# Will this change to a Trainium2 kernel pass its check?

The kernel runs 3 model parts in a row (vith, stable3, phimoe) on the 8 cores of one Trainium2 chip. It is written with Tile and Bass and kept as a source tree under src/, which a build step joins into one file. The check builds it, runs it in the instruction-level simulator with the race detector on, and compares the outputs with a reference. The source before the change passes.

## The change

~~~diff
--- a/src/common/sections.py
+++ b/src/common/sections.py
@@ -4,12 +4,12 @@
         "qkT P w_o w_up w_down own b_o b_down xo got mix mT h2 h2T x1 all2 h2r hid0 hid1 part0 part1 part2 inbox y0 n1 nT row3 "
         "bcol rows4 angles raw3 w3 tmp3 alln hn w_o3 gates gates_f chosen chosen_b count route pick pick_g back gates_all "
         "chosen_all w_gate0 w_gate1 w_gate1b w_upm cs sn P3a0 P3a1 P3b0 P3b1 part3 qkT3 qk3 v3 mix3 inbox3 mT3 rot turn "
-        "w_dn_b backs0 backs1 "
+        "w_dn_b backs "
     ).split(),
     "second": (
         "eye low lowT sel colf eps st mv rcp y0 row3 rows4 w3 hn w_o3 pick w_gate0 w_gate1 w_gate1b w_upm cs sn P3a0 P3a1 "
-        "P3b0 P3b1 part3 y1 qkT3 qk3 v3 mix3 inbox3 mT3 rot turn w_dn_b w_dn_a h hall y1b hid_rows sg hid4 hxT yx backs0 "
-        "backs1 res inbox4 y2 "
+        "P3b0 P3b1 part3 y1 qkT3 qk3 v3 mix3 inbox3 mT3 rot turn w_dn_b w_dn_a h hall y1b hid_rows sg hid4 hxT yx backs "
+        "res inbox4 y2 "
     ).split(),
 }
 def tiles(k, name):
--- a/src/phimoe/finish.py
+++ b/src/phimoe/finish.py
@@ -12,12 +12,12 @@
     s, T, pe, dve = k.s, k.t, k.pe, k.dve
     out = k.pd[d % 2][:, 0, :256]
     if i == 0:
-        pe.wait_ge(s.r_b, 2 * GAIN)
+        pe.wait_ge(s.r_b, GAIN)
         pe.wait_ge(s.r_m, GAIN)
         dve.wait_ge(s.r_res, GAIN)
     pe.wait_ge(s.d_free, max(d - 1, 0))
     for r in range(8):
-        op = pe.matmul(out, (T.backs0, T.backs1)[i][:, r, :], T.inbox4[:, r, :], start=r == 0, stop=r == 7)
+        op = pe.matmul(out, T.backs[:, r, i * 128 : i * 128 + 128], T.inbox4[:, r, :], start=r == 0, stop=r == 7)
     op.then_inc(s.d_full, 1)
     dve.wait_ge(s.d_full, d + 1)
     dve.tensor_tensor(T.y2[:, i], out, T.res[:, i], OP.add).then_inc(s.d_free, 1)
--- a/src/phimoe/plan.py
+++ b/src/phimoe/plan.py
@@ -25,9 +25,8 @@
     "sg": (48128, (128, 448), F32, 8, 8),
     "hid4": (29696, (128, 4, 128), BF, 8, 8),
     "hxT": (25600, (128, 16, 128), BF, 8, 8),
-    "yx": (53504, (128, 2048), BF, 8, 9),
-    "backs0": (50944, (128, 8, 128), BF, 6, 9),
-    "backs1": (162816, (128, 8, 128), BF, 6, 9),
+    "yx": (55040, (128, 2048), BF, 8, 9),
+    "backs": (50944, (128, 8, 256), BF, 6, 9),
     "inbox4": (200576, (128, 8, 256), BF, 8, 9),
     "res": (198528, (128, 2, 256), BF, 7, 9),
     "y2": (199552, (128, 2, 256), BF, 8, 9),
--- a/src/phimoe/route.py
+++ b/src/phimoe/route.py
@@ -50,9 +50,7 @@
     dve.tensor_copy(T.back[:], flipped(k.pd[d % 2])).then_inc(s.d_free, 1)
     return d + 1
 def send(k):
-    T = k.t
-    for i, backs in enumerate((T.backs0, T.backs1)):
-        push(k, backs[:], T.back[:, i * 128 : i * 128 + 128], k.s.r_b, k.s.t_y, repeat="R p n -> S p R n")
+    push(k, k.t.backs[:], k.t.back[:], k.s.r_b, k.s.t_y, repeat="R p n -> S p R n")
 def flipped(slot):
     return slot[:, 0, :128].bitcast(BF)
 def flip_back(k, slot):
--- a/src/schedule.py
+++ b/src/schedule.py
@@ -8,7 +8,7 @@
 def settle(k):
     s, pool = k.s, k.pool
     vith_sends = (s.t_mix, 2), (s.t_h2, 3), (s.t_n, 2), (s.t_p0, 2), (s.t_p1, 2), (s.t_p2, 2)
-    other_sends = (s.t_q0, 4), (s.t_q1, 4), (s.t_h, 1), (s.t_m, 1), (s.t_y, 9), (s.t_cr, 3), (s.hello, 1)
+    other_sends = (s.t_q0, 4), (s.t_q1, 4), (s.t_h, 1), (s.t_m, 1), (s.t_y, 8), (s.t_cr, 3), (s.hello, 1)
     for sem, n in vith_sends + other_sends:
         pool.wait_ge(sem, SENT * n)
 def store(k, out, src):
--- a/src/stable3/plan.py
+++ b/src/stable3/plan.py
@@ -11,7 +11,7 @@
     "alln": (190336, (128, 2, 8, 10, 32), BF, 4, 6),
     "hn": (200576, (128, 10, 512), BF, 4, 7),
     "w_o3": (16384, (128, 3, 2560), BF, 5, 7),
-    "P3a0": (53504, (128, 2, 384), BF, 5, 7),
+    "P3a0": (162816, (128, 2, 384), BF, 5, 7),
     "P3a1": (55040, (128, 2, 384), BF, 5, 7),
     "P3b0": (56576, (128, 2, 512), BF, 5, 7),
     "P3b1": (186496, (128, 2, 512), BF, 6, 7),
--- a/src/vith/plan.py
+++ b/src/vith/plan.py
@@ -14,7 +14,7 @@
     "P": (16384, (128, 2, 6, 768), BF, 1, 1),
     "w_o": (75776, (128, 10, 1280), BF, 0, 2),
     "w_up": (139776, (128, 10, 640), BF, 0, 4),
-    "w_down": (152576, (128, 5, 1280), BF, 0, 5),
+    "w_down": (152576, (128, 5, 1280), BF, 0, 4),
     "own": (165376, (96, 1280), BF, 0, 2),
     "b_o": (205696, (96, 1280), BF, 0, 2),
     "b_down": (208256, (96, 1280), BF, 0, 3),
@@ -27,7 +27,7 @@
     "x1": (178816, (96, 1280), F32, 2, 6),
     "all2": (16384, (128, 3, 8, 10, 2, 16), BF, 2, 4),
     "h2r": (183936, (128, 2, 1280), BF, 2, 3),
-    "hid0": (50944, (128, 5, 256), BF, 3, 5),
+    "hid0": (50944, (128, 5, 256), BF, 3, 4),
     "hid1": (53504, (128, 5, 256), BF, 3, 4),
     "part0": (56064, (128, 1280), BF, 3, 4),
     "part1": (58624, (128, 1280), BF, 3, 6),
~~~

## Review

The change merges two tiles backs0 and backs1 into one tile backs, moves P3a0 and yx, shortens w_down and hid0, and lowers a count in settle. In what order does src/schedule.py issue sections, sends and marks, and what does settle wait for?

~~~text
$ cat -n src/schedule.py | sed -n '1,50p'
1	from src.common.exchange import PAIR_GAIN, SENT
2	from src.common.sections import finished, marked
3	from src.common.types import BF
4	from src.phimoe import further
5	from src.phimoe import order as phimoe
6	from src.stable3 import order as stable3
7	from src.vith import order as vith
8	def settle(k):
9	    s, pool = k.s, k.pool
10	    vith_sends = (s.t_mix, 2), (s.t_h2, 3), (s.t_n, 2), (s.t_p0, 2), (s.t_p1, 2), (s.t_p2, 2)
11	    other_sends = (s.t_q0, 4), (s.t_q1, 4), (s.t_h, 1), (s.t_m, 1), (s.t_y, 9), (s.t_cr, 3), (s.hello, 1)
12	    for sem, n in vith_sends + other_sends:
13	        pool.wait_ge(sem, SENT * n)
14	def store(k, out, src):
15	    k.nc.sync.dma_start(out=out, in_=src, cond=k.pid == 0)
16	def store_rows(k, out, rows, c):
17	    store(k, *(x.rearrange("(a b c) n -> b a (c n)", b=16, c=c) for x in (out, rows[:, :])))
18	def run(k):
19	    tc, nc, s, outs = k.tc, k.nc, k.s, k.outs
20	    y0 = nc.dram_tensor("y0_all", [768, 1280], BF, addr_space="Shared")
21	    y1 = [nc.dram_tensor(f"y1_{g}", [256, 2560], BF, addr_space="Shared") for g in range(2)]
22	    y2 = [nc.dram_tensor(f"y2_{i}", [128, 2048], BF, addr_space="Shared") for i in range(2)]
23	    done = {(s.r_y00, PAIR_GAIN): [y0[:, :]], (s.r_y01, PAIR_GAIN): [y0[:, :]]}
24	    with tc.tile_critical(name="first", done=done):
25	        a, d = vith.front(k)
26	        a, d = vith.attention(k, a, d)
27	        a, d = vith.owner(k, a, d)
28	        a, d = vith.mlp_groups(k, a, d)
29	        a, d = stable3.first(k, a, d, y0)
30	        done |= marked(k, "first")
31	    store_rows(k, outs[0], y0, 4)
32	    tc.no_sync_barrier()
33	    done = {(s.r_y10, PAIR_GAIN): [y1[0][:, :]], (s.r_y11, PAIR_GAIN): [y1[1][:, :]]}
34	    done |= {(s.r_y20, PAIR_GAIN): [y2[0][:, :]], (s.r_y21, PAIR_GAIN): [y2[1][:, :]]}
35	    with tc.tile_critical(name="second", done=done):
36	        a, d = stable3.second(k, a, d, y1[0])
37	        k.sp.wait_ge(s.t_q1, 4 * SENT)
38	        a, d = phimoe.first_pass(k, a, d, y1[1])
39	        a, d = phimoe.output(k, a, d, y2)
40	        settle(k)
41	        done |= finished(k, "second", a, d)
42	    for g in range(2):
43	        store_rows(k, outs[1][256 * g : 256 * g + 256, :], y1[g], 2)
44	    for i in range(2):
45	        store_rows(k, outs[2][128 * i : 128 * i + 128, :], y2[i], 2)
46	    (count,) = nc.values_load_multi_w_load_instructions(
47	        k.t.count[0:1, 0:1], min_val=0, max_val=256, skip_runtime_bounds_check_because="a count of 256 tokens", bass_reorder=False
48	    )[1]
49	    further.passes(k, count, y2, outs[2])
50	    k.close.close()
~~~

The diff moves yx and backs in src/phimoe/plan.py. Which tiles of that plan lie near those bytes, and through which steps?

~~~text
$ cat -n src/phimoe/plan.py | sed -n '1,44p'
1	from concourse import mybir
2	from src.common.types import BF, F32
3	from src.phimoe.config import PIECES
4	TENSORS = {
5	    "gates": (8352, (128, 2, 2), BF, 0, 8),
6	    "gates_all": (8896, (128, 2, 16), BF, 0, 8),
7	    "chosen_all": (8960, (128, 2, 16), BF, 4, 8),
8	    "gates_f": (11808, (128, 4), F32, 4, 8),
9	    "chosen": (11840, (128, 4), F32, 4, 8),
10	    "chosen_b": (11872, (128, 4), BF, 4, 8),
11	    "count": (11904, (128, 1), mybir.dt.int32, 4, 8),
12	    "route": (11936, (128, 72), F32, 4, 8),
13	    "pick": (12224, (128, 2, 128), BF, 4, 8),
14	    "pick_g": (12736, (128, 2, 128), BF, 4, 8),
15	    "back": (13248, (128, 256), BF, 4, 8),
16	    "w_gate0": (75776, (128, 16, 448), BF, 3, 8),
17	    "w_gate1": (90112, (128, 12, 448), BF, 3, 8),
18	    "w_gate1b": (100864, (128, 4, 448), BF, 4, 8),
19	    "w_upm": (104448, (128, 2, 16, 448), BF, 4, 8),
20	    "w_dn_b": (62720, (128, 3, 2048), BF, 7, 8),
21	    "w_dn_a": (31744, (128, 4, 2048), BF, 8, 8),
22	    "h": (58624, (64, 2048), BF, 7, 7),
23	    "hall": (190336, (128, 2, 2048), BF, 7, 8),
24	    "hid_rows": (4768, (128, 512), BF, 8, 8),
25	    "sg": (48128, (128, 448), F32, 8, 8),
26	    "hid4": (29696, (128, 4, 128), BF, 8, 8),
27	    "hxT": (25600, (128, 16, 128), BF, 8, 8),
28	    "yx": (53504, (128, 2048), BF, 8, 9),
29	    "backs0": (50944, (128, 8, 128), BF, 6, 9),
30	    "backs1": (162816, (128, 8, 128), BF, 6, 9),
31	    "inbox4": (200576, (128, 8, 256), BF, 8, 9),
32	    "res": (198528, (128, 2, 256), BF, 7, 9),
33	    "y2": (199552, (128, 2, 256), BF, 8, 9),
34	    "part4": (133120, (128, 2, 2048), BF, 8, 9),
35	    "yx2": (141312, (128, 2048), BF, 8, 9),
36	    "extra": (145408, (128, 2048), BF, 8, 9),
37	    "back2": (149504, (128, 256), BF, 8, 9),
38	}
39	EARLY = ["g_p", "b_p", "gates", "gates_all"]
40	FIRST = [f"gate0{i}" for i in range(PIECES)] + [f"gate1{i}" for i in range(PIECES - 2)]
41	MIDDLE = [f"gate1{i}" for i in range(PIECES - 2, PIECES)] + [f"up{x}{i}" for i in range(2) for x in range(2)]
42	MIDDLE_B = [f"up{x}{i}" for i in range(2, PIECES) for x in range(2)]
43	LATE_B = [f"dn1{j}" for j in range(3)]
44	LATE_A = [f"dn0{j}{h}" for j in range(3) for h in range(2)] + ["dn03", "dn13"]
~~~

Open hazards: P3a0 over w_down, backs over hid0 and hid1, yx over P3a1, P3b0 and h, remote writes into backs, and the counts r_b and t_y. Which lines use these tiles and counts?

~~~text
$ grep -rnE 'backs|r_b\b|t_y\b|T\.back|t\.back|w_down|\bhid0|\bhid1|P3a|P3b|\byx|T\.h\b|t\.h\b' src
src/main.py:10:    spec |= {"vith_w_down": rows, "stable3_w_o": rows}
src/stable3/plan.py:14:    "P3a0": (53504, (128, 2, 384), BF, 5, 7),
src/stable3/plan.py:15:    "P3a1": (55040, (128, 2, 384), BF, 5, 7),
src/stable3/plan.py:16:    "P3b0": (56576, (128, 2, 512), BF, 5, 7),
src/stable3/plan.py:17:    "P3b1": (186496, (128, 2, 512), BF, 6, 7),
src/stable3/finish.py:23:    push(k, dst, k.t.y1[32:64, :], k.s.r_y10, k.s.t_y, repeat="R (i p) n -> S i R p n", sizes={"i": 2})
src/stable3/finish.py:27:    push(k, dst, k.t.y1b[64:96, :], k.s.r_y11, k.s.t_y, repeat="R (i p) n -> S i R p n", sizes={"i": 2})
src/stable3/attend.py:9:    return ((T.P3a0, T.P3a1), (T.P3b0, T.P3b1))[i % 2][b]
src/schedule.py:11:    other_sends = (s.t_q0, 4), (s.t_q1, 4), (s.t_h, 1), (s.t_m, 1), (s.t_y, 9), (s.t_cr, 3), (s.hello, 1)
src/common/sections.py:4:        "qkT P w_o w_up w_down own b_o b_down xo got mix mT h2 h2T x1 all2 h2r hid0 hid1 part0 part1 part2 inbox y0 n1 nT row3 "
src/common/sections.py:6:        "chosen_all w_gate0 w_gate1 w_gate1b w_upm cs sn P3a0 P3a1 P3b0 P3b1 part3 qkT3 qk3 v3 mix3 inbox3 mT3 rot turn "
src/common/sections.py:7:        "w_dn_b backs0 backs1 "
src/common/sections.py:10:        "eye low lowT sel colf eps st mv rcp y0 row3 rows4 w3 hn w_o3 pick w_gate0 w_gate1 w_gate1b w_upm cs sn P3a0 P3a1 "
src/common/sections.py:11:        "P3b0 P3b1 part3 y1 qkT3 qk3 v3 mix3 inbox3 mT3 rot turn w_dn_b w_dn_a h hall y1b hid_rows sg hid4 hxT yx backs0 "
src/common/sections.py:12:        "backs1 res inbox4 y2 "
src/common/sems.py:16:    "r_n1", "r_n2", "r_h", "r_b", "r_res",
src/common/sems.py:18:    "t_mix", "t_h2", "t_n", "t_h", "t_y", "t_cr",
src/vith/mlp.py:8:    return (k.t.hid0, k.t.hid1)[g % 2]
src/vith/mlp.py:32:    pe.wait_ge(s.ld[N["w_down"] % 16], 16 * (N["w_down"] // 16 + 1))
src/vith/mlp.py:44:                op = pe.matmul(ps[:, h, :320], hidden(k, g)[:, f, i * 128 : i * 128 + 128], T.w_down[:, f, lo : lo + 320], start=f == 0, stop=f == HID - 1)
src/vith/plan.py:17:    "w_down": (152576, (128, 5, 1280), BF, 0, 5),
src/vith/plan.py:30:    "hid0": (50944, (128, 5, 256), BF, 3, 5),
src/vith/plan.py:31:    "hid1": (53504, (128, 5, 256), BF, 3, 4),
src/vith/plan.py:43:THIRD = ["w_up", "w_down"]
src/vith/finish.py:21:    push(k, dst, src, (k.s.r_y00, k.s.r_y01)[u > 0], k.s.t_y, repeat="R (i p) n -> S i R p n", sizes={"i": 2 * groups})
src/vith/load.py:50:    load(k, "w_down", k.t.w_down[:], k.ins["vith_w_down"].rearrange("(p j) n -> p j n", p=128))
src/phimoe/experts.py:56:        yield slot[:, u, :], T.back2[:, i * 128 : i * 128 + 128], T.yx2[:, lo : lo + 512], True, True
src/phimoe/experts.py:110:        (eng.copy if eng is k.act else eng.tensor_copy)(k.t.yx[:, c * 512 : c * 512 + 512], slot[:, 0, :]).then_inc(free, 1)
src/phimoe/norm.py:12:    norm.center(k, n, k.t.y1[ROWS, :2048], ROWS, k.t.h[ROWS, :])
src/phimoe/norm.py:14:    push(k, k.t.hall[:], k.t.h[ROWS, :], k.s.r_h, k.s.t_h, repeat="R (i p) n -> S (R p) i n", sizes={"i": 2})
src/phimoe/route.py:50:    dve.tensor_copy(T.back[:], flipped(k.pd[d % 2])).then_inc(s.d_free, 1)
src/phimoe/route.py:54:    for i, backs in enumerate((T.backs0, T.backs1)):
src/phimoe/route.py:55:        push(k, backs[:], T.back[:, i * 128 : i * 128 + 128], k.s.r_b, k.s.t_y, repeat="R p n -> S p R n")
src/phimoe/plan.py:28:    "yx": (53504, (128, 2048), BF, 8, 9),
src/phimoe/plan.py:29:    "backs0": (50944, (128, 8, 128), BF, 6, 9),
src/phimoe/plan.py:30:    "backs1": (162816, (128, 8, 128), BF, 6, 9),
src/phimoe/plan.py:35:    "yx2": (141312, (128, 2048), BF, 8, 9),
src/phimoe/further.py:11:    k.dve.tensor_copy(T.back2[:], route.flipped(pd[1]))
src/phimoe/further.py:24:        k.dve.tensor_copy(T.yx2[:, c * 512 : c * 512 + 512], slot[:, 0, :])
src/phimoe/finish.py:6:    push(k, k.t.res[:], k.t.y1[ROWS, :2048], k.s.r_res, k.s.t_y, rearrange="R (i p) (S n) -> S (R p) i n", sizes={"i": 2, "S": 8})
(46 lines in all)
~~~

The phases of the plan do not show the real order. At which place do lines 73 to 106 of src/stable3/order.py issue route.send, and what stands between it and the pair work?

~~~text
$ cat -n src/stable3/order.py | sed -n '73,106p'
73	def first(k, a, d, y0):
74	    def second_rows(a, d):
75	        d = vith_order.fold(k, 1, d)
76	        vith_finish.norm_group(k, 8, 1, d)
77	        return a, d
78	    def second_columns(a, d):
79	        return a, vith_finish.flip_group(k, 8, 1, d)
80	    def third_rows(a, d):
81	        return a, vith_order.fold(k, 2, d)
82	    a, d = pair(k, 0, a, d, v=second_rows, values=second_columns, last=third_rows)
83	    phimoe_load.late_b(k, d)
84	    k.pool.wait_ge(k.s.d_free, d)
85	    for u, n in ((1, 2), (0, 1)):
86	        vith_finish.send_rows(k, y0, u, n)
87	    route.send(k)
88	    return a, d
89	def second(k, a, d, y1):
90	    rows = []
91	    def fold(a, d):
92	        a = finish.fold_rows(k, 0, len(rows), a)
93	        rows.append(a)
94	        if len(rows) == 2:
95	            finish.give_credit(k, a)
96	            phimoe_finish.send_input(k, a)
97	        return a, d
98	    def norm(a, d):
99	        phimoe_norm.root(k, 9, rows)
100	        return a, d
101	    def send(a, d):
102	        phimoe_norm.send(k, 9)
103	        return a, d
104	    a, d = pair(k, 2, a, d, qk=fold, scores=fold, weights=norm, values=send)
105	    finish.send_first(k, y1, rows[1])
106	    return a, d
~~~

The grep printed 40 of 46 lines and stopped inside src/phimoe/finish.py. Which reads, waits and sends does the whole of that file hold?

~~~text
$ cat -n src/phimoe/finish.py | sed -n '1,28p'
1	from src.common.exchange import GAIN, push
2	from src.common.types import OP
3	from src.phimoe.config import ROWS
4	def send_input(k, after_a):
5	    k.pool.wait_ge(k.s.a_free, after_a)
6	    push(k, k.t.res[:], k.t.y1[ROWS, :2048], k.s.r_res, k.s.t_y, rearrange="R (i p) (S n) -> S (R p) i n", sizes={"i": 2, "S": 8})
7	def send_experts(k, after_a, after_d):
8	    k.pool.wait_ge(k.s.a_free, after_a)
9	    k.pool.wait_ge(k.s.d_free, after_d)
10	    push(k, k.t.inbox4[:], k.t.yx[:], k.s.r_m, k.s.t_m, rearrange="R p (S n) -> S p R n", sizes={"S": 8})
11	def combine(k, i, d):
12	    s, T, pe, dve = k.s, k.t, k.pe, k.dve
13	    out = k.pd[d % 2][:, 0, :256]
14	    if i == 0:
15	        pe.wait_ge(s.r_b, 2 * GAIN)
16	        pe.wait_ge(s.r_m, GAIN)
17	        dve.wait_ge(s.r_res, GAIN)
18	    pe.wait_ge(s.d_free, max(d - 1, 0))
19	    for r in range(8):
20	        op = pe.matmul(out, (T.backs0, T.backs1)[i][:, r, :], T.inbox4[:, r, :], start=r == 0, stop=r == 7)
21	    op.then_inc(s.d_full, 1)
22	    dve.wait_ge(s.d_full, d + 1)
23	    dve.tensor_tensor(T.y2[:, i], out, T.res[:, i], OP.add).then_inc(s.d_free, 1)
24	    return d + 1
25	def send_output(k, i, after_d, y2):
26	    k.pool.wait_ge(k.s.d_free, after_d)
27	    dst = y2[i][:, :].rearrange("p (r n) -> p r n", r=8)
28	    push(k, dst, k.t.y2[:, i], (k.s.r_y20, k.s.r_y21)[i], k.s.t_y, repeat="R p n -> S p R n")
~~~

The chooser of P3a0 is src/stable3/attend.py line 9. Where does that file write and read it, and after what waits on the PE?

~~~text
$ cat -n src/stable3/attend.py | sed -n '1,39p'
1	from src.common.flip import blocks
2	from src.common.softmax import exp_scores, lift, multiply, neg_max, weigh
3	from src.common.types import AX
4	from src.stable3.config import HEADS
5	def tile(x, h, i):
6	    return x[:, h, i * 128 : i * 128 + 128]
7	def weights_of(k, i, b):
8	    T = k.t
9	    return ((T.P3a0, T.P3a1), (T.P3b0, T.P3b1))[i % 2][b]
10	def row_max(k, i, b, d, after_a):
11	    T, ps, n = k.t, k.pd[d % 2], (i + 1) * 128
12	    k.pe.wait_ge(k.s.a_free, after_a)
13	    pieces = []
14	    for x in range(2):
15	        h = 2 * b + x
16	        pieces.append((ps[:, x, :n], tile(T.qkT3, h, i), T.qkT3[:, HEADS + h, :n], True, False))
17	        pieces.append((ps[:, x, n - 128 : n], T.eye[:], T.low[:], False, True))
18	    return neg_max(k, d, pieces, ps[:, :, :n], T.qk3[:, i, 2 * b : 2 * b + 2, 80], AX.X)
19	def lift_tile(k, i, d, scored):
20	    T, flat = k.t, blocks(k.pd[d % 2], 4, 128)
21	    return lift(k, d, max(scored, d - 1), flat, [T.qk3[:, i, h, :] for h in range(HEADS)], flat, T.qkT3[:, :HEADS, i * 128 : i * 128 + 128])
22	def weights(k, i, b, a, after_d):
23	    T, ps, n = k.t, k.pa[a % 2], (i + 1) * 128
24	    k.pe.wait_ge(k.s.d_free, after_d)
25	    pieces = []
26	    for x in range(2):
27	        h = 2 * b + x
28	        for j in range(i + 1):
29	            pieces.append((ps[:, x, j * 128 : j * 128 + 128], tile(T.qkT3, HEADS + h, j), tile(T.qkT3, h, i), True, j < i))
30	        pieces.append((ps[:, x, n - 128 : n], T.eye[:], T.lowT[:], False, True))
31	    return exp_scores(k, a, pieces, [(weights_of(k, i, b)[:, :, :n], ps[:, :, :n])])
32	def values(k, i, d, after_a):
33	    s, T, pe = k.s, k.t, k.pe
34	    sums = k.pd[d % 2][:, 0, :324].rearrange("p (h e) -> p h e", e=81)
35	    pe.wait_ge(s.a_free, after_a)
36	    pe.wait_ge(s.d_free, max(d - 1, 0))
37	    pieces = [(sums[:, h, :], tile(weights_of(k, i, h // 2), h % 2, j), T.v3[:, j, h, :], j == 0, j == i) for h in range(HEADS) for j in range(i + 1)]
38	    multiply(k, pieces).then_inc(s.d_full, 1)
39	    return weigh(k, d, 4 + i, sums, 4, T.mix3[:, i, :320].rearrange("p (h e) -> p h e", e=80))
~~~

The grep showed w_down read by the PE at src/vith/mlp.py line 44. The order of the MLP groups against the first pair of stable3 decides w_down. How does src/vith/order.py interleave them?

~~~text
$ cat -n src/vith/order.py | sed -n '115,192p'
115	            if n == 0 and j == 1:
116	                a = value_rows(5, a)
117	        held = a
118	    warm.keep_d(k, d, k.t.qkT[:, 0, :512], 5)
119	    d = attend.values(k, 3, d, held)
120	    return a, d
121	def owner(k, a, d):
122	    out_proj.send_mix(k, 1, d)
123	    warm.keep_d(k, d, k.t.qkT[:, 0, :512], 8)
124	    weights.combine(k, 0)
125	    a, d = out_proj.flip_mix(k, a, d)
126	    warm.keep_d(k, d, k.t.qkT[:, 0, :512], 2)
127	    after = a, d
128	    for j in range(1, 4):
129	        weights.combine(k, j)
130	    for cols in (slice(0, 640), slice(640, 960), slice(960, 1280)):
131	        d = out_proj.project(k, cols, d, *after)
132	        last = norm2.part(k, 6, cols, d)
133	    phimoe_load.first(k, d)
134	    norm2.rows(k, 6, last)
135	    norm2.send_first(k, 6)
136	    a = weights.bias(k, a)
137	    a, d = norm2.columns(k, 6, a, d)
138	    norm2.send(k, a, d)
139	    norm2.add_bias(k, 6)
140	    some = k.t.raw3[:, 0, 0].rearrange("p j c -> p (j c)")[:, :512]
141	    warm.keep_d(k, d, some, 12)
142	    warm.table(k, FN.Gelu_apprx_tanh)
143	    for j in range(4, 6):
144	        weights.combine(k, j)
145	    a, d = norm2.first_columns(k, a, d)
146	    k.pe.wait_ge(k.s.a_free, a - 1)
147	    for _ in range(3):
148	        k.pe.matmul(k.pa[a % 2][:, 0, :], k.t.eye[:], some, start=True, stop=True)
149	    return a, d
150	def fold(k, g, d):
151	    d = finish.fold_group(k, g, d)
152	    finish.give_credit(k, g, d)
153	    return d
154	def mlp_groups(k, a, d):
155	    for f in range(HID):
156	        a = mlp.up(k, 0, GROUPS[0], f, a, d)
157	    weights.combine(k, 6)
158	    phimoe_load.middle(k, a)
159	    held = a
160	    for i in range(2):
161	        a, d = mlp.down(k, 0, i, a, d, held)
162	        mlp.send(k, 0, i, a, d)
163	    for f in range(HID):
164	        a = mlp.up(k, 1, GROUPS[1], f, a, d)
165	        if f % 2 == 0:
166	            weights.combine(k, 7 + f // 2)
167	    held = a
168	    sends = []
169	    for i in range(2):
170	        a, d = mlp.down(k, 1, i, a, d, held, None if i else lambda d: fold(k, 0, d))
171	        if i == 0:
172	            finish.norm_group(k, 7, 0, d)
173	        sends.append((i, a, d))
174	    for f in range(HID):
175	        a = mlp.up(k, 2, GROUPS[2], f, a, d)
176	        if f == 0:
177	            d = finish.flip_group(k, 7, 0, d)
178	            for i, *held in sends:
179	                mlp.send(k, 1, i, *held)
180	            route.choose(k, d)
181	        if f == 2:
182	            d = route.places(k, d)
183	    stable3_load.late(k, a)
184	    phimoe_load.middle_b(k)
185	    qkv3.order_tokens(k, 0)
186	    qkv3.prepare(k, a)
187	    d = route.first_pass(k, d)
188	    held = a
189	    for i in range(2):
190	        a, d = mlp.down(k, 2, i, a, d, held)
191	        mlp.send(k, 2, i, a, d)
192	    return a, d
~~~

Lines 154 to 192 of src/vith/order.py put the PE reads of w_down before stable3.first in src/schedule.py line 29. The new yx, 55040 to 59136, covers the first 512 bytes of h at 58624, which src/phimoe/norm.py line 14 sends. Which lines wait for t_h, r_h or t_m?

~~~text
$ grep -rnE '\bt_h\b|\br_h\b|\bt_m\b|\br_m\b|\bcr[0-9]\b|ROWS' src
src/stable3/finish.py:19:    credit(k, k.s.cr2)
src/stable3/out_proj.py:42:        k.pool.wait_ge(s.cr2, GAIN)
src/schedule.py:11:    other_sends = (s.t_q0, 4), (s.t_q1, 4), (s.t_h, 1), (s.t_m, 1), (s.t_y, 9), (s.t_cr, 3), (s.hello, 1)
src/common/sems.py:15:    "r_in0", "r_in1", "r_in2", "r_in3", "r_m",
src/common/sems.py:16:    "r_n1", "r_n2", "r_h", "r_b", "r_res",
src/common/sems.py:18:    "t_mix", "t_h2", "t_n", "t_h", "t_y", "t_cr",
src/common/sems.py:19:    "t_p0", "t_p1", "t_p2", "t_q0", "t_q1", "t_m",
src/common/sems.py:20:    "cr0", "cr2", "hello",
src/vith/norm2.py:8:ROWS = slice(0, 96)
src/vith/norm2.py:11:    return norm.part(k, n, k.t.x1[:], ROWS, 1280, range(cols.start // 320, cols.stop // 320))
src/vith/norm2.py:13:    norm.root(k, n, ROWS, last)
src/vith/norm2.py:14:    norm.center(k, n, k.t.x1[:], ROWS, k.t.h2[:])
src/vith/norm2.py:25:    flip(k, halves[0], T.h2[:], ROWS, range(4), 10).then_inc(s.a_full, 1)
src/vith/norm2.py:27:    flip(k, halves[1], T.h2[:], ROWS, range(4, 10), 10).then_inc(s.d_full, 1)
src/vith/mlp.py:56:        k.pool.wait_ge(s.cr0, GAIN)
src/vith/finish.py:17:        credit(k, k.s.cr0)
src/vith/out_proj.py:5:ROWS = slice(0, 96)
src/vith/out_proj.py:23:    flip(k, halves[0], src, ROWS, range(5), 10).then_inc(s.a_full, 1)
src/vith/out_proj.py:25:    flip(k, halves[1], src, ROWS, range(5, 10), 10).then_inc(s.d_full, 1)
src/vith/out_proj.py:41:            op = pe.matmul(ps[ROWS, u, :320], T.mT[:, j, :], T.w_o[:, j, lo : lo + 320], start=j == 0, stop=j == 9)
src/vith/out_proj.py:46:    k.dve.tensor_tensor(x1, ps[ROWS, :n, :320], xo, OP.add).then_inc(s.d_free, 1)
src/vith/embed.py:5:ROWS = slice(0, 128)
src/vith/embed.py:10:        last = norm.part(k, t, k.t.xs[:, t], ROWS, 1280, quarters)
src/vith/embed.py:11:    norm.root(k, t, ROWS, last)
src/vith/embed.py:14:    norm.center(k, t, k.t.xs[:, t], ROWS, k.t.xn[:, t % 2])
src/vith/embed.py:21:        op = flip(k, blocks(slot[:, u : u + 1], 5, 128), k.t.xn[:, t % 2], ROWS, range(5 * u, 5 * u + 5), 10)
src/phimoe/experts.py:65:    k.pe.wait_ge(s.r_h, GAIN)
src/phimoe/norm.py:3:from src.phimoe.config import ROWS
src/phimoe/norm.py:7:        last = norm.part(k, n, k.t.y1[ROWS, :2048], ROWS, 2048, [c])
src/phimoe/norm.py:8:    norm.root(k, n, ROWS, last)
src/phimoe/norm.py:12:    norm.center(k, n, k.t.y1[ROWS, :2048], ROWS, k.t.h[ROWS, :])
src/phimoe/norm.py:14:    push(k, k.t.hall[:], k.t.h[ROWS, :], k.s.r_h, k.s.t_h, repeat="R (i p) n -> S (R p) i n", sizes={"i": 2})
src/phimoe/config.py:5:ROWS = slice(32, 64)
src/phimoe/finish.py:3:from src.phimoe.config import ROWS
src/phimoe/finish.py:6:    push(k, k.t.res[:], k.t.y1[ROWS, :2048], k.s.r_res, k.s.t_y, rearrange="R (i p) (S n) -> S (R p) i n", sizes={"i": 2, "S": 8})
src/phimoe/finish.py:10:    push(k, k.t.inbox4[:], k.t.yx[:], k.s.r_m, k.s.t_m, rearrange="R p (S n) -> S p R n", sizes={"S": 8})
src/phimoe/finish.py:16:        pe.wait_ge(s.r_m, GAIN)
~~~

The grep shows t_h waited for in src/schedule.py line 11 alone, at the end; src/phimoe/experts.py line 65 waits for r_h. The open hazard is the DMA read of h against the write of yx columns 1792 to 2047. In what order does src/phimoe/order.py run first_pass and output?

~~~text
$ cat -n src/phimoe/order.py | sed -n '1,24p'
1	from src.common import warm
2	from src.phimoe import experts, finish
3	from src.stable3 import finish as stable3_finish
4	def first_pass(k, a, d, y1b):
5	    experts.clear(k)
6	    a, d = experts.gather(k, a, d)
7	    a = experts.gates(k, a, d)
8	    d = experts.hidden(k, d, a)
9	    warm.keep_d(k, d, some(k), 3)
10	    d = experts.units(k, d)
11	    for h in range(2):
12	        a = stable3_finish.fold_rows(k, 1, h, a)
13	    stable3_finish.send_second(k, y1b, a)
14	    a, d = experts.down(k, a, d)
15	    finish.send_experts(k, a, d)
16	    return a, d
17	def some(k):
18	    return k.t.w_upm[:, 0].rearrange("p b n -> p (b n)")[:, :512]
19	def output(k, a, d, y2):
20	    warm.keep_d(k, d, some(k), 23)
21	    for i in range(2):
22	        d = finish.combine(k, i, d)
23	        finish.send_output(k, i, d, y2)
24	    return a, d
~~~

The writer of yx is at src/phimoe/experts.py line 110. Which waits stand in the lines before it, and between which engines does that file choose?

~~~text
$ cat -n src/phimoe/experts.py | sed -n '1,80p'
1	from src.common.consts import col
2	from src.common.exchange import GAIN
3	from src.common.flip import blocks
4	from src.common.softmax import multiply
5	from src.common.stream import N
6	from src.common.types import FN, OP
7	from src.phimoe.config import UNITS
8	def gather_pieces(k, slot, q):
9	    T = k.t
10	    for j in range(4):
11	        for i in range(2):
12	            yield slot[:, 0, j * 128 : j * 128 + 128], T.hall[:, i, 4 * q + j :: 16], T.pick[:, i, :], i == 0, i == 1
13	def gathered(k, eng, slot, q):
14	    for j in range(4):
15	        b, ps = 4 * q + j, slot[:, 0, j * 128 : j * 128 + 128]
16	        if eng is k.act:
17	            op = eng.activation(k.t.hxT[:, b, :], ps, FN.Identity, scale=col(k, "g_p", b), bias=col(k, "b_p", b))
18	        else:
19	            op = eng.tensor_scalar(k.t.hxT[:, b, :], ps, col(k, "g_p", b), col(k, "b_p", b), OP.mult, OP.add)
20	    return op
21	def block(k, n, x, b):
22	    T = k.t
23	    if n == "up":
24	        return T.w_upm[:, x, b]
25	    if x == 0:
26	        return T.w_gate0[:, b]
27	    if isinstance(b, slice):
28	        return T.w_gate1[:, b] if b.start < 12 else T.w_gate1b[:, b.start - 12 : b.stop - 12]
29	    return T.w_gate1[:, b] if b < 12 else T.w_gate1b[:, b - 12]
30	def unit_pieces(k, slot, n, blocks=range(16)):
31	    for b in blocks:
32	        for x in range(2):
33	            rows = slice(64 * x, 64 * x + 64)
34	            yield slot[rows, 0, :UNITS], k.t.hxT[:, b, rows], block(k, n, x, b), b == 0, b == 15
35	def flip_units(k, slot):
36	    out = blocks(slot, 5, 128)
37	    for j, lo in enumerate((0, 128, 256, 384, 320)):
38	        op = k.pe.transpose(out[:, j, :], k.t.hid_rows[:, lo : lo + 128], k.t.eye[:])
39	    return op
40	def flipped_units(k, copy, slot):
41	    out = blocks(slot, 5, 128)
42	    copy(k.t.hid4[:, :3], out[:, :3])
43	    copy(k.t.hid4[:, 3, :64], out[:, 3, :64])
44	    return copy(k.t.hid4[64:, 3, 64:], out[64:, 4, 64:])
45	def down_pieces(k, slot, c):
46	    T = k.t
47	    cols = slice(c * 512, c * 512 + 512)
48	    for j in range(4):
49	        for x in range(2):
50	            w = T.w_dn_b[:, j, cols] if x and j < 3 else T.w_dn_a[:, j, cols]
51	            yield slot[64 * x : 64 * x + 64, 0, :], T.hid4[:, j, 64 * x : 64 * x + 64], w, j == 0, j == 3
52	def back_pieces(k, slot, i, c):
53	    T = k.t
54	    for u in range(2):
55	        lo = c * 1024 + u * 512
56	        yield slot[:, u, :], T.back2[:, i * 128 : i * 128 + 128], T.yx2[:, lo : lo + 512], True, True
57	def landed(k, last):
58	    for n in range(N[last] - 7, N[last] + 1):
59	        k.pe.wait_ge(k.s.ld[n % 16], 16 * (n // 16 + 1))
60	def ring(k, q, a, d):
61	    s = k.s
62	    return ((k.act, s.a_free, s.a_full, a, k.pa[a % 2]), (k.dve, s.d_free, s.d_full, d, k.pd[d % 2]))[q % 2]
63	def gather(k, a, d):
64	    s = k.s
65	    k.pe.wait_ge(s.r_h, GAIN)
66	    for q in range(4):
67	        eng, free, full, n, slot = ring(k, q, a, d)
68	        k.pe.wait_ge(free, max(n - 1, 0))
69	        multiply(k, gather_pieces(k, slot, q)).then_inc(full, 1)
70	        eng.wait_ge(full, n + 1)
71	        gathered(k, eng, slot, q).then_inc(free, 1)
72	        a, d = a + (q % 2 == 0), d + q % 2
73	    return a, d
74	def clear(k):
75	    k.dve.memset(k.t.hid_rows[:, UNITS:], 0.0)
76	    k.dve.memset(k.t.hid4[:64, 3, 64:], 0.0)
77	def gates(k, a, d):
78	    s, T, pe, act, slot = k.s, k.t, k.pe, k.act, k.pa[a % 2]
79	    landed(k, "up17")
80	    for q, (free, n) in enumerate(((s.a_free, a - 1), (s.d_free, d - 1), (s.a_free, a), (s.d_free, d))):
~~~

Of src/phimoe/experts.py lines 81 to 112 only the copy at line 110 was printed. Which waits stand before the copy to yx, and does the DVE or ACT write chunk 3?

~~~text
$ cat -n src/phimoe/experts.py | sed -n '78,112p'
78	    s, T, pe, act, slot = k.s, k.t, k.pe, k.act, k.pa[a % 2]
79	    landed(k, "up17")
80	    for q, (free, n) in enumerate(((s.a_free, a - 1), (s.d_free, d - 1), (s.a_free, a), (s.d_free, d))):
81	        pe.wait_ge(free, n)
82	        op = multiply(k, unit_pieces(k, slot, "gate", range(4 * q, 4 * q + 4)))
83	    op.then_inc(s.a_full, 1)
84	    act.wait_ge(s.a_full, a + 1)
85	    act.activation(T.sg[:], slot[:, 0, :UNITS], FN.Silu).then_inc(s.a_free, 1)
86	    return a + 1
87	def hidden(k, d, after_a):
88	    s, T, pe, dve = k.s, k.t, k.pe, k.dve
89	    pe.wait_ge(s.d_free, max(d - 1, 0))
90	    multiply(k, unit_pieces(k, k.pd[d % 2], "up")).then_inc(s.d_full, 1)
91	    dve.wait_ge(s.a_free, after_a)
92	    dve.wait_ge(s.d_full, d + 1)
93	    dve.tensor_tensor(T.hid_rows[:, :UNITS], T.sg[:], k.pd[d % 2][:, 0, :UNITS], OP.mult).then_inc(s.d_free, 1)
94	    return d + 1
95	def units(k, d):
96	    s = k.s
97	    k.pe.wait_ge(s.d_free, d)
98	    flip_units(k, k.pd[d % 2]).then_inc(s.d_full, 1)
99	    k.dve.wait_ge(s.d_full, d + 1)
100	    flipped_units(k, k.dve.tensor_copy, k.pd[d % 2]).then_inc(s.d_free, 1)
101	    return d + 1
102	def down(k, a, d):
103	    landed(k, "dn13")
104	    k.pe.wait_ge(k.s.d_free, d)
105	    for c in range(4):
106	        eng, free, full, n, slot = ring(k, c + 1, a, d)
107	        k.pe.wait_ge(free, max(n - 1, 0))
108	        multiply(k, down_pieces(k, slot, c)).then_inc(full, 1)
109	        eng.wait_ge(full, n + 1)
110	        (eng.copy if eng is k.act else eng.tensor_copy)(k.t.yx[:, c * 512 : c * 512 + 512], slot[:, 0, :]).then_inc(free, 1)
111	        a, d = a + c % 2, d + (c % 2 == 0)
112	    return a, d
~~~

Writer of yx chunk 3 is ACT (ring with q = 4) after PE work, with no wait on t_h in down. Does the check report a race between the send of h and the write of yx?

## Verdict

1. The change joins backs0 and backs1 into backs (50944 to 55040), moves P3a0 to 162816 and yx to 55040, and sends one push for two.
2. Counts: t_y drops to 8, made of two sends of y0 rows, one of backs, one of res, two of y1 and two of y2. combine waits for r_b at GAIN, matching one push. No count hazard was found.
3. P3a0 lies on w_down. The last PE read, down(2, 1) in src/vith/order.py line 190, precedes the scores on the PE, whose a_full the exp likely awaits. Closed but for exp_scores, which was not read.
4. backs lies on hid0 and hid1. A peer sends it after the fold of group 2, which likely needs this core's part sent after down. fold_group was not read, so this is slightly open.
5. yx now ends at 59136, while h starts at 58624, and its rows 32 to 63 are sent. ACT writes columns 1792 to 2047 over bytes that the push in src/phimoe/norm.py line 14 reads. The old yx ended at 57600, clear of h.
6. gather waits for r_h, which shows that data reached this core, not that its own send to seven others was read. t_h is awaited in settle alone, after the write.
7. Ring order might prove the read; this is open, yet the race weighs most and likely fires.

Forecast: data race.

## The check

~~~text
tile_stack_vith_stable3_phimoe.py: 45 modules, 1782 lines
E   concourse.bass_interp.WorkerRaceCondition: Worker process crashed during simulation: 1 (exit code 1), 3 (exit code 1), 5 (exit code 1), 6 (exit code 1), 7 (exit code 1), 8 (exit code 1)
E   Worker 1 raised bass_rust.RaceCondition: Single-core race (core 0)
E   WRITE(timed_kernel/yx_194) without proper synchronization with prior op READ(timed_kernel/h_188) that updates t_h to 16, but this WRITE only waited on t_h >= 0. The prior op reads the source of core 0's remote-DMA group 24: 8 of 8 directions arrived; core 0 semaphore 134: arrival value 2, this WRITE is ordered after 16; core 6 semaphore 134: arrival value 8, this WRITE is ordered after 0; core 5 semaphore 134: arrival value 8, this WRITE is ordered after 0; core 4 semaphore 134: arrival value 10, this WRITE is ordered after 0; core 2 semaphore 134: arrival value 8, this WRITE is ordered after 0; core 1 semaphore 134: arrival value 10, this WRITE is ordered after 0; core 3 semaphore 134: arrival value 10, this WRITE is ordered after 0; core 7 semaphore 134: arrival value 10, this WRITE is ordered after 0 (semaphore values counted in increments since the start of the program).
E   Prior Instruction I-2821 :  PL RemoteDMABroadcastHostgenTriggerAnt wait:S[n_xn]>=10 out=[dt.bfloat16@timed_kernel/hall_189_set:[[4096, 128], [1, 4096]]] in=[dt.bfloat16@timed_kernel/h_188_set+65536:[[2048, 32], [1, 2048]]] contiguous_bytes=4096 remote_sem=134 remote_sem_name=r_h local_sem_update=SyncUpdate(sync_type='semaphore', id=146, ant_name='t_h', update_mode='sem-add-imm', update_value=16, update_reg=None) src_stride_d=0 src_stride_i=4194304 src_stride_j=262144 dst_stride_s=4194304 dst_stride_i=4096 dst_stride_j=262144 dim_i=2 dim_j=16 dst_shared=False cce=0 cce_dtype=0 replica_group_size=8 port_peer_only=False  layer=timed_kernel
E   Current Instruction I-3262 : ACT TensorCopy wait:S[a_full]>=104 out=[dt.bfloat16@timed_kernel/yx_194_set+1536:[[2048, 128], [1, 512]]] in=[dt.float32@pa1_set:[[1024, 128], [1, 512]]]  update:S[a_free]++1 layer=timed_kernel
E   Prior READ AP: PhysicalAccessPattern(ap=[[2048, 16], [32768, 2], [1, 2048]], offset=65536, dtype=dt.bfloat16, dynamic_ap_info=None, memref='timed_kernel/h_188', memsetref='timed_kernel/h_188_set', shape_register=None, bass_ap=None)
E   Current WRITE AP: PhysicalAccessPattern(ap=[[2048, 128], [1, 512]], offset=1536, dtype=dt.bfloat16, dynamic_ap_info=None, memref='timed_kernel/yx_194', memsetref='timed_kernel/yx_194_set', shape_register=None, bass_ap=None)
E   Shadow view of prior READ:1742
E   Shadow view of current WRITE:2052
E   Prior Instruction Traceback:
E     File "test_sim_stack_vith_stable3_phimoe.py", line 1161, in test_tile_stack_vith_stable3_phimoe
E       _rtest()
E     File "test_sim_stack_vith_stable3_phimoe.py", line 867, in test_tile_stack_vith_stable3_phimoe
E       _ret = tile_stack_vith_stable3_phimoe_kernel(tc, ins, outs)
E     File "src/main.py:13, in tile_stack_vith_stable3_phimoe_kernel
E       schedule__run(common_kernel__open_kernel(tc, ins, outs))
E     File "src/schedule.py:36, in schedule__run
E       a, d = stable3_order__second(k, a, d, y1[0])
E     File "src/stable3/order.py:104, in stable3_order__second
E       a, d = stable3_order__pair(k, 2, a, d, qk=fold, scores=fold, weights=norm, values=send)
E     File "src/stable3/order.py:52, in stable3_order__pair
E       a, d = also("values", a, d)
E     File "src/stable3/order.py:28, in also
E       return extra[place](a, d) if place in extra else (a, d)
E     File "src/stable3/order.py:102, in send
E       phimoe_norm__send(k, 9)
E     File "src/phimoe/norm.py:14, in phimoe_norm__send
E       common_exchange__push(k, k.t.hall[:], k.t.h[phimoe_config__ROWS, :], k.s.r_h, k.s.t_h, repeat="R (i p) n -> S (R p) i n", sizes={"i": 2})
E     File "src/common/exchange.py:8, in common_exchange__push
E       k.pool.remote_dma_broadcast_einops(dst, src, recv, sent, **pattern)
E     File "concourse/bass.py", line 830, in remote_dma_broadcast_einops
E   Current Instruction Traceback:
E     File "test_sim_stack_vith_stable3_phimoe.py", line 1161, in test_tile_stack_vith_stable3_phimoe
E       _rtest()
E     File "test_sim_stack_vith_stable3_phimoe.py", line 867, in test_tile_stack_vith_stable3_phimoe
E       _ret = tile_stack_vith_stable3_phimoe_kernel(tc, ins, outs)
E     File "src/main.py:13, in tile_stack_vith_stable3_phimoe_kernel
E       schedule__run(common_kernel__open_kernel(tc, ins, outs))
E     File "src/schedule.py:38, in schedule__run
...
E     File "src/phimoe/experts.py:110, in phimoe_experts__down
E       (eng.copy if eng is k.act else eng.tensor_copy)(k.t.yx[:, c * 512 : c * 512 + 512], slot[:, 0, :]).then_inc(free, 1)
E   caused by RuntimeError: in instruction I-3262: OpDebugInfo(OpDebugInfoData { op_name: None, tensorizer_id: None, filename: Some("tile_stack_vith_stable3_phimoe.py"), lineno: Some(457), bass_funcname: Some("phimoe_experts__down"), kernel_name: Some("test_tile_stack_vith_stable3_phimoe:timed_kernel"), 
E   (The other workers' errors are in this exception's `raised`, and on stderr.)
1 failed
~~~

## Finding the cause

The check named the write of yx at src/phimoe/experts.py line 110 on ACT against the pool push that reads h, with t_h only awaited at 0. Does check.log name another tile pair for the other workers?

~~~text
$ grep -rnE 'without proper synchronization|SemaphoreRace|raised bass_rust' check.log
451:E   Worker 1 raised bass_rust.RaceCondition: Single-core race (core 0)
452:E   WRITE(timed_kernel/yx_194) without proper synchronization with prior op READ(timed_kernel/h_188) that updates t_h to 16, but this WRITE only waited on t_h >= 0. The prior op reads the source of core 0's remote-DMA group 24: 8 of 8 directions arrived; core 0 semaphore 134: arrival value 2, this WRITE is ordered
~~~

A wait on t_h in experts.down would run at each call of it. Which callers use experts.down, and does src/phimoe/further.py call it again?

~~~text
$ grep -rnE 'experts|down\(|t_h\b|SENT' src/phimoe
src/phimoe/experts.py:102:def down(k, a, d):
src/phimoe/norm.py:2:from src.common.exchange import SENT, push
src/phimoe/norm.py:11:        k.dve.wait_ge(sem, 2 * SENT)
src/phimoe/norm.py:14:    push(k, k.t.hall[:], k.t.h[ROWS, :], k.s.r_h, k.s.t_h, repeat="R (i p) n -> S (R p) i n", sizes={"i": 2})
src/phimoe/order.py:2:from src.phimoe import experts, finish
src/phimoe/order.py:5:    experts.clear(k)
src/phimoe/order.py:6:    a, d = experts.gather(k, a, d)
src/phimoe/order.py:7:    a = experts.gates(k, a, d)
src/phimoe/order.py:8:    d = experts.hidden(k, d, a)
src/phimoe/order.py:10:    d = experts.units(k, d)
src/phimoe/order.py:14:    a, d = experts.down(k, a, d)
src/phimoe/order.py:15:    finish.send_experts(k, a, d)
src/phimoe/further.py:4:from src.phimoe import experts, route
src/phimoe/further.py:14:        multiply(k, experts.gather_pieces(k, slot, q))
src/phimoe/further.py:15:        experts.gathered(k, eng, slot, q)
src/phimoe/further.py:16:    multiply(k, experts.unit_pieces(k, pa[1], "gate"))
src/phimoe/further.py:17:    multiply(k, experts.unit_pieces(k, pd[1], "up"))
src/phimoe/further.py:20:    experts.flip_units(k, pa[0])
src/phimoe/further.py:21:    experts.flipped_units(k, k.act.copy, pa[0])
src/phimoe/further.py:23:        multiply(k, experts.down_pieces(k, slot, c))
src/phimoe/further.py:27:            multiply(k, experts.back_pieces(k, slot, i, c))
src/phimoe/finish.py:7:def send_experts(k, after_a, after_d):
src/phimoe/load.py:2:from src.common.exchange import GAIN, SENT
src/phimoe/load.py:4:from src.phimoe import experts
src/phimoe/load.py:17:    load(k, f"{n}{x}{i}", experts.block(k, n, x, slice(m * i, m * i + m)), w, window=window)
src/phimoe/load.py:41:        k.sp.wait_ge(sem, 2 * SENT)
~~~

The grep of check.log printed two lines of one race, for yx and h, and the last result showed that src/phimoe/order.py line 14 is where experts.down is called. Does an ACT wait on t_h before chunk 3 of yx clear the check?

The message names the ACT copy to yx at byte offset 55040 plus 3072, against the pool push from src/phimoe/norm.py line 14, which still may read h. yx now spans 55040 to 59136 and h starts at 58624, so the last 512 bytes of yx lie on h, also on the sent rows 32 to 63. The push counts its finished reads on t_h, up to 16. The ACT copy in src/phimoe/experts.py line 110 waited for a_full alone; r_h at gather shows what arrived on this core, not that the seven other directions were read. The changed yx row in src/phimoe/plan.py set it off: the old yx ended at 57600, below h. The cure is a wait on t_h at SENT before chunk 3.

~~~diff
--- a/src/phimoe/experts.py
+++ b/src/phimoe/experts.py
@@ -1,5 +1,5 @@
 from src.common.consts import col
-from src.common.exchange import GAIN
+from src.common.exchange import GAIN, SENT
 from src.common.flip import blocks
 from src.common.softmax import multiply
 from src.common.stream import N
@@ -107,6 +107,8 @@
         k.pe.wait_ge(free, max(n - 1, 0))
         multiply(k, down_pieces(k, slot, c)).then_inc(full, 1)
         eng.wait_ge(full, n + 1)
+        if c == 3:
+            eng.wait_ge(k.s.t_h, SENT)
         (eng.copy if eng is k.act else eng.tensor_copy)(k.t.yx[:, c * 512 : c * 512 + 512], slot[:, 0, :]).then_inc(free, 1)
         a, d = a + c % 2, d + (c % 2 == 0)
     return a, d
~~~

The race between yx and h likely disappears, because ACT then starts chunk 3 after the send of h has read its source on this core. The other moved tiles, backs and P3a0, likely raise no report, so the check likely passes; the fold of group 2 remains unread.

~~~text
tile_stack_vith_stable3_phimoe.py: 45 modules, 1784 lines
Relative error of output 0 in the simulator: 3.503e-03
Relative error of output 1 in the simulator: 5.013e-03
Relative error of output 2 in the simulator: 6.032e-03
1 passed
~~~

The fix was run again with one part left out at a time (lines of the changed kernel):
- src/phimoe/experts.py:2: needed; without it: E   NameError: name 'SENT' is not defined
- src/phimoe/experts.py:110: needed; without it: E   concourse.bass_interp.WorkerRaceCondition: Worker process crashed during simulation: 1 (exit code 1), 3 (exit code 1), 4 (exit code 1), 5 (exit code 1), 6 (exit code 1), 7 (exit code 1), 8 (exit c

## Why

The changed row in src/phimoe/plan.py puts yx at 55040 to 59136, while h starts at 58624, so columns 1792 to 2047 of yx, in chunk 3, overlap h, also on the rows 32 to 63 that the pool push in src/phimoe/norm.py line 14 reads. That push updates t_h to 16; the ACT copy at src/phimoe/experts.py line 110 was ordered after t_h at 0 only. The check raised RaceCondition on that pair. With an ACT wait on t_h at SENT before chunk 3 it passed; with that wait left out it ended in WorkerRaceCondition.

To carry away: in these runs a yx that overlapped h failed while its write was not ordered after the send's t_h, and held once ACT waited for it; the old yx ended below h and passed without that wait.

Read before the verdict: src/schedule.py:1-50, src/phimoe/plan.py:1-44, src/stable3/order.py:73-106, src/phimoe/finish.py:1-28, src/stable3/attend.py:1-39, src/vith/order.py:115-192, src/phimoe/order.py:1-24, src/phimoe/experts.py:1-80, src/phimoe/experts.py:78-112.
